# Will this change to a Trainium2 kernel pass its check?

The kernel runs 3 model parts in a row (beit, qwen317, starcoder3) on the 8 cores of one Trainium2 chip. It is written with Tile and Bass and kept as a source tree under src/, which a build step joins into one file. The check builds it, runs it in the instruction-level simulator with the race detector on, and compares the outputs with a reference. The source before the change passes.

## The change

~~~diff
--- a/src/beit/ln1.py
+++ b/src/beit/ln1.py
@@ -1,6 +1,6 @@
 from src.beit import fold, load
 from src.beit.config import FT, TILES
-from src.common import clock, stream
+from src.common import clock, consts, stream
 from src.common.counts import ROOT_LN1, STAT_LN1
 from src.common.kit import ACT, ADD, MUL, SUB
 SEMS = ("l_z", "l_st", "l_hn", "l_tr", "l_ev", "l_qk", "l_v", "l_qe", "l_ve")
@@ -45,6 +45,8 @@
         if i < TILES:
             nc.wait_ge(s["stat"], STAT_LN1 + i + 1)
             nc.activation(k.sb("b_rs")[:, i : i + 1], k.sb("b_mv")[:, i, 1:2], ACT.Sqrt, bias=k.sb("eps6")[:]).then_inc(s["root"], 1)
+        if i == 0:
+            consts.loads(k, nc, 1, 3)
         if i != 1 and i <= TILES:
             n = max(i - 1, 0)
             nc.wait_ge(s["l_tr"], n + 1)
--- a/src/beit/load.py
+++ b/src/beit/load.py
@@ -2,7 +2,7 @@
 from src.beit.config import ORDER, SLOT, TILES
 from src.common.consts import VECS, column
 from src.common.kit import ADD, MUL
-WQKV, BV, TOEP, WO, WUP, FILL, SMALL, WDOWN, END = 2, 8, 9, 10, 12, 13, 18, 25, 26
+WQKV, BV, TOEP, WO, WUP, SMALL, FILL, WDOWN, END = 2, 8, 9, 10, 12, 13, 20, 25, 26
 X = (0, 1, 5, 6, 7)
 SEMS = ("b_pre", "b_ga")
 MIXED = (("a_in", 80),)
@@ -16,18 +16,19 @@
     out.append((k.sb("b_toep")[:], bass.AP(bias[:, :].tensor, 0, [[1, 128], [1279, 2], [1, 1152]]), None))
     wo = rows(k, "beit_w_o")
     out += [(k.sb("b_wo")[:, j : j + 4, :], wo[:, j : j + 4, :], None) for j in (0, 4)]
-    out.append((k.sb("b_wup")[:], rows(k, "beit_w_up"), None))
-    assert len(out) == FILL
+    assert len(out) == WUP
     return out
 def loads(k, pid):
     x = k.ins["beit_x"]
-    out = [(k.sb(name)[:], k.ins[src][:].partition_broadcast(80), None) for name, src in (("b_bo", "beit_b_o"), ("b_lsa", "beit_ls_a"))]
+    out = [(k.sb("b_wup")[:], rows(k, "beit_w_up"), None)]
+    out += [(k.sb(name)[:], k.ins[src][:].partition_broadcast(80), None) for name, src in (("b_bo", "beit_b_o"), ("b_lsa", "beit_ls_a"))]
     for i in ORDER:
         a = SLOT[i]
         out.append((k.sb("b_xown")[a * 16 : (a + 1) * 16, :], x[bass.ds(pid * 16 + i * 128, 16), :], None))
-    out.append((k.sb("b_wdown")[:], rows(k, "beit_w_down"), MIXED))
-    assert len(out) == END - SMALL
+    assert len(out) == FILL - WUP
     return out
+def down_load(k):
+    return [(k.sb("b_wdown")[:], rows(k, "beit_w_down"), (("l_qe", 3 * TILES), ("l_ve", TILES)))]
 def by_eight(w):
     return w.rearrange("(p j) c -> p j c", j=8)
 def gains(k, engine):
--- a/src/beit/mlp.py
+++ b/src/beit/mlp.py
@@ -12,6 +12,7 @@
     if g == 0:
         clock.spin(k, 3, 10)
         stream.landed(k, nc, load.WUP)
+        nc.wait_ge(s["q_gain"], 2)
     nc.wait_ge(s[f"h_in{g}"], exchange.LANDED)
     for m in range(MT):
         if g:
--- a/src/beit/plan.py
+++ b/src/beit/plan.py
@@ -7,7 +7,7 @@
     folded, _ = stack(W1 + 35_328, ("b_wf", (128, 3, 8, 128), BF), ("b_bvb", (128, 128), F32), ("b_vrow", (1, 128), F32), ("b_one", (1, 128), F32),
                       ("b_kb", (128, 1), F32))
     weights2, _ = stack(ACTS + 40_960, ("b_p", (128, 3, 640), BF))
-    packs, _ = stack(ACTS + 55_296, ("vec_rows0", (128, 128), BF), ("vec_rows1", (128, 128), BF), ("vec_rows2", (128, 128), BF))
+    packs, _ = stack(ACTS + 55_296, ("vec_rows0", (128, 128), BF), ("vec_rows1", (128, 128), BF))
     first, _ = stack(ACTS, ("b_x", (128, 5, 1024), BF), ("b_hT", (128, 8, 640), BF))
     attn, end = stack(ACTS + 20_480, ("b_qT", (128, 2, 640), BF), ("b_kT", (128, 640), BF), ("b_v", (128, 5, 128), BF),
                       ("b_pT", (128, 2, 640), BF), ("b_mix", (128, 5, 128), BF), ("b_gb", (128, 2, 8), BF), ("b_g32", (128, 8), F32))
--- a/src/common/consts.py
+++ b/src/common/consts.py
@@ -7,7 +7,7 @@
 )
 WIDTH = tuple(sum(n for _, n in pack) for pack in PACKS)
 SEMS = ("c_pool", "c_d", "c_v0", "c_v1", "c_v2", "c_p")
-VECS = (7, 8, 9)
+VECS = (7, 8, 12)
 PLACE = ((3, 600), (2, 0), (2, 64))
 MASKED = -1e30
 def rows():
@@ -22,11 +22,12 @@
                 return k.sb(f"vecs{p}")[:, at + j : at + j + n]
             at += count
     raise KeyError(name)
-def loads(k, engine, p):
+def loads(k, engine, p, first=0, last=None):
     at = 0
-    for name, n in PACKS[p]:
+    for m, (name, n) in enumerate(PACKS[p]):
         src = k.ins[name][:].rearrange("(j f) -> j f", f=128)
-        engine.dma_start(out=k.sb(f"vec_rows{p}")[at : at + n, :], in_=src).then_inc(k.sem[f"c_v{p}"], 16)
+        if first <= m and (last is None or m < last):
+            engine.dma_start(out=k.sb(f"vec_rows{p}")[at : at + n, :], in_=src).then_inc(k.sem[f"c_v{p}"], 16)
         at += n
 def pool(k):
     nc, s = k.nc.gpsimd, k.sem["c_pool"]
@@ -44,7 +45,7 @@
 def turned(k, p):
     return k.bank_bf(PLACE[p][0])[:, PLACE[p][1] : PLACE[p][1] + WIDTH[p]]
 def vecs_dve(k, p):
-    k.nc.vector.wait_ge(k.sem["c_p"], 3 if p else 1)
+    k.nc.vector.wait_ge(k.sem["c_p"], p + 1)
     k.nc.vector.tensor_copy(k.sb(f"vecs{p}")[:], turned(k, p)).then_inc(k.sem["c_d"], 1)
 def dve_late(k):
     nc, s, ident = k.nc.vector, k.sem, k.sb("ident")
@@ -52,7 +53,7 @@
     nc.tensor_copy(k.sb("ident32")[:], ident[:]).then_inc(s["c_d"], 1)
     with k.nc.allow_low_precision("sums of zeros and one 1 are exact"):
         nc.tensor_reduce(k.sb("pick")[:], ident[:].rearrange("p (r q) -> p q r", q=16), axis=FREE, op=ADD).then_inc(s["c_d"], 1)
-    nc.wait_ge(s["c_d"], 11)
+    nc.wait_ge(s["c_d"], 10)
     nc.tensor_copy(k.sb("spread")[:, 112:128], k.sb("pick")[:]).then_inc(s["c_d"], 1)
 def pe(k, p):
     nc, s, n = k.nc.tensor, k.sem, WIDTH[p]
--- a/src/qwen/load.py
+++ b/src/qwen/load.py
@@ -1,25 +1,25 @@
-from src.beit.load import END as BEIT_END, FILL, MIXED, SMALL, rows
+from src.beit.load import END as BEIT_END, FILL, MIXED, WDOWN as BEIT_WDOWN, rows
 from src.common.kit import MUL
 WQ = FILL
 WKV = WQ + 1
-WO = BEIT_END + 2
-WDOWN = WO + 3
+WO = BEIT_END + 1
+WDOWN = WO + 4
 END = WDOWN + 6
-GATE_UP = (WKV + 2, WKV + 3, BEIT_END, BEIT_END + 1, WO + 1, WO + 2)
+GATE_UP = (WKV + 2, WKV + 3, BEIT_END, WO + 1, WO + 2, WO + 3)
 SEMS = ("q_small_in", "q_gain")
 def gate_up(k, c, n, credits):
     return k.sb("q_wgu")[:, c, :, n * 256 : (n + 1) * 256], rows(k, f"qwen317_w_{('gate', 'up')[n]}")[:, :, c * 256 : (c + 1) * 256], credits
 def first_loads(k):
     out = [(k.sb("q_wqkv")[:, :, lo : lo + n], rows(k, f"qwen317_w_{name}"), None) for name, lo, n in (("q", 0, 256), ("k", 256, 128), ("v", 384, 128))]
     out += [gate_up(k, 0, 0, None), gate_up(k, 0, 1, None)]
-    assert len(out) == SMALL - FILL
+    assert len(out) == BEIT_WDOWN - FILL
     return out
 def loads(k):
     normed, handed, joined = (("h_in1", 16),), (("y_in1", 16), ("ss_in1", 16)), (("h2_in0", 16),)
-    out = [gate_up(k, 1, 0, MIXED), gate_up(k, 1, 1, MIXED), (k.sb("q_wo")[:], rows(k, "qwen317_w_o"), normed),
+    out = [gate_up(k, 1, 0, MIXED), (k.sb("q_wo")[:], rows(k, "qwen317_w_o"), normed), gate_up(k, 1, 1, handed),
            gate_up(k, 2, 0, handed), gate_up(k, 2, 1, handed)]
     down = rows(k, "qwen317_w_down")
-    out += [(k.sb("q_wdown")[:, m, :], down[:, m, :], handed if m < 3 else joined) for m in range(6)]
+    out += [(k.sb("q_wdown")[:, m, :], down[:, m, :], handed if m < 2 else joined) for m in range(6)]
     assert len(out) == END - BEIT_END
     return out
 def small_sp(k):
@@ -30,10 +30,10 @@
         k.nc.sync.dma_start(out=k.sb("q_gnrow")[0:1, n * 128 : (n + 1) * 128], in_=k.ins[f"qwen317_g_{name}"][:].unsqueeze(0)).then_inc(s, 16)
 def gains_pe(k):
     k.nc.tensor.wait_ge(k.sem["q_small_in"], 64)
-    k.nc.tensor.matmul(k.bank(6)[:, 0:256], k.sb("ones")[0:1, :], k.sb("q_gnrow")[0:1, :], start=True, stop=True).then_inc(k.sem["q_gain"], 1)
+    k.nc.tensor.matmul(k.bank(2)[:, 256:512], k.sb("ones")[0:1, :], k.sb("q_gnrow")[0:1, :], start=True, stop=True).then_inc(k.sem["q_gain"], 1)
 def gains_dve(k):
     k.nc.vector.wait_ge(k.sem["q_gain"], 1)
-    k.nc.vector.tensor_copy(k.sb("q_gn")[:].rearrange("p n c -> p (n c)"), k.bank(6)[:, 0:256]).then_inc(k.sem["q_gain"], 1)
+    k.nc.vector.tensor_copy(k.sb("q_gn")[:].rearrange("p n c -> p (n c)"), k.bank(2)[:, 256:512]).then_inc(k.sem["q_gain"], 1)
 def tables_pool(k):
     nc, cs, gn, tab = k.nc.gpsimd, k.sb("q_cs"), k.sb("q_gn"), k.sb("q_tab")
     nc.wait_ge(k.sem["o_d"], 13)
--- a/src/qwen/plan.py
+++ b/src/qwen/plan.py
@@ -13,7 +13,7 @@
     attn2, _ = stack(W1, ("q_opart", (128, 2, 2048), BF))
     attn3, end = stack(ACTS + 45_568, ("b_hg", (128, 2, 256), BF), ("q_mixT", (128, 2, 2, 128), BF))
     attn4, end = stack(ACTS + 49_152, ("q_tab", (128, 2, 4, 3, 64), F32))
-    gains, _ = stack(ACTS + 56_064, ("q_gnrow", (1, 256), BF))
+    rows, _ = stack(W2 + 73_728, ("vec_rows2", (128, 128), BF), ("q_gnrow", (1, 256), BF))
     wide = [row for name in ("q_h_all", "q_h2_all") for row in stack(ACTS, (f"{name}0", (128, 8, 256), BF))[0] + stack(ACTS + 33_792, (f"{name}1", (128, 8, 256), BF))[0]]
     recv, _ = stack(ACTS + 4_096, ("q_recv_o", (128, 2, 2048), BF))
     recv2, _ = stack(W2, ("q_recv", (128, 2, 2048), BF))
@@ -24,5 +24,5 @@
                       *mlp.ROWS, ("r_sq", (128, 2, 256), F32), ("r_g", (128, 2, 384), F32), ("r_tok", (128, 2, 64), F32), ("r_rs", (128, 2, 16), F32),
                       ("s_mom", (128, 2, 48), F32), ("s_h", (128, 2, 384), BF))
     assert end <= ACTS + 58_880, end - ACTS
-    return weights + early + attn + attn2 + attn3 + attn4 + gains + recv + recv2 + wide + inputs + tok + part + acts
+    return weights + early + attn + attn2 + attn3 + attn4 + rows + recv + recv2 + wide + inputs + tok + part + acts
 
--- a/src/sections/first.py
+++ b/src/sections/first.py
@@ -18,9 +18,9 @@
     b_ln1.pe(k)
     b_attn.pe(k)
     consts.pe(k, 1)
+    b_oproj.pe(k)
     consts.pe(k, 2)
     q_load.gains_pe(k)
-    b_oproj.pe(k)
     b_mlp.up_pe(k, 0)
     b_mlp.down_pe(k, 0)
     b_mlp.down_pe(k, 1)
@@ -54,6 +54,7 @@
 def act(k):
     b_load.gains(k, k.nc.scalar)
     consts.loads(k, k.nc.scalar, 0)
+    consts.loads(k, k.nc.scalar, 1, 0, 3)
     b_ln1.act(k)
     b_attn.act(k)
     b_oproj.act(k)
@@ -88,11 +89,11 @@
     b_ln1.dve(k)
     b_attn.dve(k)
     consts.vecs_dve(k, 1)
-    consts.vecs_dve(k, 2)
     consts.dve_late(k)
     b_load.small_dve(k)
+    b_oproj.dve(k)
     q_load.gains_dve(k)
-    b_oproj.dve(k)
+    consts.vecs_dve(k, 2)
     b_mlp.down_dve(k, 0)
     b_mlp.down_dve(k, 1)
     for a in (0, 1):
@@ -125,8 +126,8 @@
 def pool(k):
     consts.pool(k)
     b_fold.scale_pool(k)
+    b_oproj.residual_pool(k)
     b_attn.pool(k)
-    b_oproj.residual_pool(k)
     b_oproj.pool(k)
     q_load.tables_pool(k)
     b_mlp.down_pool(k, 0)
@@ -145,10 +146,10 @@
     q_oproj.empty_pool(k, 1)
 def sp(k):
     stream.issue(k, b_load.first_loads(k), 0)
+    stream.issue(k, b_load.loads(k, k.nc.sync.partition_id()), b_load.WUP)
     stream.issue(k, q_load.first_loads(k), b_load.FILL)
-    consts.loads(k, k.nc.sync, 1)
+    stream.issue(k, b_load.down_load(k), b_load.WDOWN)
+    q_load.small_sp(k)
     consts.loads(k, k.nc.sync, 2)
-    q_load.small_sp(k)
-    stream.issue(k, b_load.loads(k, k.nc.sync.partition_id()), b_load.SMALL)
     stream.issue(k, q_load.loads(k), b_load.END, b_load.END)
 
~~~

## Review

The change moves DMA loads, PSUM banks, the rows tiles and several engine orders. This look asks where the first section orders its loads and engines, in src/sections/first.py.

~~~text
$ cat -n src/sections/first.py | sed -n '1,80p'
1	from src.beit import attn as b_attn
2	from src.beit import fold as b_fold
3	from src.beit import ln1 as b_ln1
4	from src.beit import load as b_load
5	from src.beit import mlp as b_mlp
6	from src.beit import oproj as b_oproj
7	from src.beit import tail as b_tail
8	from src.common import clock, consts, stream
9	from src.qwen import attn as q_attn
10	from src.qwen import load as q_load
11	from src.qwen import oproj as q_oproj
12	from src.qwen import qkv as q_qkv
13	def pe(k):
14	    k.nc.tensor.wait_ge(k.sem["c_pool"], 4)
15	    clock.spin(k, 3, 6)
16	    consts.pe(k, 0)
17	    clock.spin(k, 2, 3)
18	    b_ln1.pe(k)
19	    b_attn.pe(k)
20	    consts.pe(k, 1)
21	    consts.pe(k, 2)
22	    q_load.gains_pe(k)
23	    b_oproj.pe(k)
24	    b_mlp.up_pe(k, 0)
25	    b_mlp.down_pe(k, 0)
26	    b_mlp.down_pe(k, 1)
27	    b_mlp.up_pe(k, 1, lambda m: m % 2 and b_tail.reduce_pe(k, m // 2))
28	    b_tail.square_pe(k, 0)
29	    b_tail.square_pe(k, 1)
30	    b_mlp.down_pe(k, 2)
31	    q_qkv.pe(k, 0, 0, 16)
32	    q_qkv.pe(k, 1, 0, 8)
33	    q_attn.turn_pe(k, 0)
34	    q_qkv.pe(k, 1, 8, 12)
35	    q_attn.scores_pe(k, 0)
36	    q_qkv.pe(k, 1, 12, 16)
37	    b_mlp.down_pe(k, 3)
38	    q_attn.weights_pe(k, 0)
39	    q_attn.mix_pe(k, 0)
40	    q_oproj.pe(k, 0, 0, 2)
41	    q_attn.turn_pe(k, 1)
42	    q_oproj.pe(k, 0, 2, 4)
43	    q_attn.scores_pe(k, 1)
44	    b_mlp.down_pe(k, 4)
45	    q_attn.weights_pe(k, 1)
46	    q_attn.mix_pe(k, 1)
47	    q_oproj.sum_pe(k, 0)
48	    q_oproj.pe(k, 1, 0, 2)
49	    q_oproj.square_pe(k, 0)
50	    q_oproj.pe(k, 1, 2, 4)
51	    b_tail.late_pe(k)
52	    for a in range(5):
53	        b_tail.rows_pe(k, a)
54	def act(k):
55	    b_load.gains(k, k.nc.scalar)
56	    consts.loads(k, k.nc.scalar, 0)
57	    b_ln1.act(k)
58	    b_attn.act(k)
59	    b_oproj.act(k)
60	    b_mlp.up_act(k, 0)
61	    b_mlp.down_act(k, 0)
62	    b_mlp.down_act(k, 1)
63	    b_mlp.up_act(k, 1, 0, 2)
64	    b_tail.square_act(k, 0)
65	    b_mlp.up_act(k, 1, 2, 4)
66	    b_tail.square_act(k, 1)
67	    b_tail.square_out(k, 0)
68	    b_tail.square_out(k, 1)
69	    k.warm("Sqrt", 5)
70	    b_mlp.down_act(k, 2)
71	    q_qkv.root_act(k, 0)
72	    q_qkv.root_act(k, 1)
73	    q_qkv.empty_act(k, 0)
74	    q_attn.soft_act(k, 0)
75	    b_mlp.down_act(k, 3)
76	    q_qkv.empty_act(k, 1)
77	    q_oproj.empty_act(k, 0)
78	    q_attn.soft_act(k, 1)
79	    b_mlp.down_act(k, 4)
80	    k.warm("Sqrt", 2)
~~~

This look asks what order the vector, pool and sync engines follow in the second half of first.py.

~~~text
$ cat -n src/sections/first.py | sed -n '80,153p'
80	    k.warm("Sqrt", 2)
81	    q_oproj.rows_act(k, 0)
82	    q_oproj.empty_act(k, 1)
83	    for a in range(5):
84	        b_tail.rows_act(k, a)
85	def dve(k):
86	    consts.dve(k)
87	    b_ln1.zeros_dve(k)
88	    b_ln1.dve(k)
89	    b_attn.dve(k)
90	    consts.vecs_dve(k, 1)
91	    consts.vecs_dve(k, 2)
92	    consts.dve_late(k)
93	    b_load.small_dve(k)
94	    q_load.gains_dve(k)
95	    b_oproj.dve(k)
96	    b_mlp.down_dve(k, 0)
97	    b_mlp.down_dve(k, 1)
98	    for a in (0, 1):
99	        b_tail.reduce_dve(k, a)
100	        b_tail.gain_dve(k, a)
101	    b_mlp.down_dve(k, 2)
102	    q_qkv.order_dve(k, 0)
103	    q_qkv.order_dve(k, 1)
104	    q_qkv.root_dve(k, 0)
105	    q_qkv.root_dve(k, 1)
106	    q_qkv.rotate_dve(k, 0)
107	    q_attn.turn_dve(k, 0)
108	    q_attn.soft_dve(k, 0)
109	    q_attn.norm_dve(k, 0)
110	    q_attn.weights_dve(k, 0)
111	    q_attn.mix_dve(k, 0)
112	    b_mlp.down_dve(k, 3)
113	    q_qkv.rotate_dve(k, 1)
114	    q_oproj.empty_dve(k, 0)
115	    q_attn.turn_dve(k, 1)
116	    q_attn.soft_dve(k, 1)
117	    b_mlp.down_dve(k, 4)
118	    q_attn.norm_dve(k, 1)
119	    q_attn.weights_dve(k, 1)
120	    q_attn.mix_dve(k, 1)
121	    q_oproj.rows_dve(k, 0)
122	    q_oproj.norm_dve(k, 0)
123	    q_oproj.empty_dve(k, 1)
124	    b_tail.late_dve(k)
125	def pool(k):
126	    consts.pool(k)
127	    b_fold.scale_pool(k)
128	    b_attn.pool(k)
129	    b_oproj.residual_pool(k)
130	    b_oproj.pool(k)
131	    q_load.tables_pool(k)
132	    b_mlp.down_pool(k, 0)
133	    b_mlp.down_pool(k, 1)
134	    b_tail.early_pool(k, 0)
135	    b_tail.early_pool(k, 1)
136	    b_tail.square_pool(k, 0)
137	    b_tail.square_pool(k, 1)
138	    b_mlp.down_pool(k, 2)
139	    q_qkv.value_pool(k, 0)
140	    q_qkv.value_pool(k, 1)
141	    b_mlp.down_pool(k, 3)
142	    q_oproj.empty_pool(k, 0)
143	    b_mlp.down_pool(k, 4)
144	    q_oproj.norm_pool(k, 0)
145	    q_oproj.empty_pool(k, 1)
146	def sp(k):
147	    stream.issue(k, b_load.first_loads(k), 0)
148	    stream.issue(k, q_load.first_loads(k), b_load.FILL)
149	    consts.loads(k, k.nc.sync, 1)
150	    consts.loads(k, k.nc.sync, 2)
151	    q_load.small_sp(k)
152	    stream.issue(k, b_load.loads(k, k.nc.sync.partition_id()), b_load.SMALL)
153	    stream.issue(k, q_load.loads(k), b_load.END, b_load.END)
~~~

The second half showed small_dve before gains_dve, attn pool before residual_pool, and sync order at lines 146-153. In src/common/consts.py, what packs, semaphores and counts do loads, pe, vecs_dve and dve_late use?

~~~text
$ cat -n src/common/consts.py | sed -n '1,61p'
1	from concourse import mybir
2	from src.common.kit import ADD, BF, F32, FREE
3	PACKS = (
4	    (("beit_b_q", 1), ("beit_b_k", 1)),
5	    (("beit_g_m", 8), ("beit_b_m", 8), ("beit_b_up", 4), ("beit_b_down", 8), ("beit_ls_m", 8)),
6	    (("qwen317_g_a", 16), ("qwen317_g_m", 16), ("starcoder3_g_m", 24), ("starcoder3_b_m", 24), ("starcoder3_b_up", 6)),
7	)
8	WIDTH = tuple(sum(n for _, n in pack) for pack in PACKS)
9	SEMS = ("c_pool", "c_d", "c_v0", "c_v1", "c_v2", "c_p")
10	VECS = (7, 8, 9)
11	PLACE = ((3, 600), (2, 0), (2, 64))
12	MASKED = -1e30
13	def rows():
14	    return [("ident", (128, 128), BF), ("flip", (128, 128), BF), ("pick", (128, 16), BF), ("spread", (128, 240), BF), ("ident32", (128, 128), F32), ("ones", (128, 128), BF),
15	            *((f"vecs{p}", (128, w), F32) for p, w in enumerate(WIDTH)),
16	            ("mask", (128, 128), BF), ("warm", (128, 8), F32), ("ones32", (128, 1), F32), ("twos32", (128, 1), F32), ("eps6", (128, 1), F32), ("eps5", (128, 1), F32)]
17	def column(k, name, j, n=1):
18	    for p, pack in enumerate(PACKS):
19	        at = 0
20	        for other, count in pack:
21	            if other == name:
22	                return k.sb(f"vecs{p}")[:, at + j : at + j + n]
23	            at += count
24	    raise KeyError(name)
25	def loads(k, engine, p):
26	    at = 0
27	    for name, n in PACKS[p]:
28	        src = k.ins[name][:].rearrange("(j f) -> j f", f=128)
29	        engine.dma_start(out=k.sb(f"vec_rows{p}")[at : at + n, :], in_=src).then_inc(k.sem[f"c_v{p}"], 16)
30	        at += n
31	def pool(k):
32	    nc, s = k.nc.gpsimd, k.sem["c_pool"]
33	    for name in ("ident", "flip", "mask"):
34	        nc.memset(k.sb(name)[:], 0.0).then_inc(s, 1)
35	    differ, least = mybir.AluOpType.not_equal, mybir.AluOpType.is_ge
36	    for n, (name, step, base, op, fill) in enumerate((("ident", -1, 0, differ, 1.0), ("flip", 1, -127, differ, 1.0), ("mask", -1, 0, least, MASKED))):
37	        t = k.sb(name)[:]
38	        nc.wait_ge(s, n + 1)
39	        nc.affine_select(out=t, in_=t, pattern=[[step, 128]], compare_op=op, fill=fill, base=base, channel_multiplier=1).then_inc(s, 1)
40	def dve(k):
41	    nc, s = k.nc.vector, k.sem
42	    for name, value in (("eps6", 1e-6), ("eps5", 1e-5), ("ones", 1.0), ("ones32", 1.0), ("twos32", 2.0), ("spread", 0.0)):
43	        nc.memset(k.sb(name)[:], value).then_inc(s["c_d"], 1)
44	def turned(k, p):
45	    return k.bank_bf(PLACE[p][0])[:, PLACE[p][1] : PLACE[p][1] + WIDTH[p]]
46	def vecs_dve(k, p):
47	    k.nc.vector.wait_ge(k.sem["c_p"], 3 if p else 1)
48	    k.nc.vector.tensor_copy(k.sb(f"vecs{p}")[:], turned(k, p)).then_inc(k.sem["c_d"], 1)
49	def dve_late(k):
50	    nc, s, ident = k.nc.vector, k.sem, k.sb("ident")
51	    nc.wait_ge(s["c_pool"], 4)
52	    nc.tensor_copy(k.sb("ident32")[:], ident[:]).then_inc(s["c_d"], 1)
53	    with k.nc.allow_low_precision("sums of zeros and one 1 are exact"):
54	        nc.tensor_reduce(k.sb("pick")[:], ident[:].rearrange("p (r q) -> p q r", q=16), axis=FREE, op=ADD).then_inc(s["c_d"], 1)
55	    nc.wait_ge(s["c_d"], 11)
56	    nc.tensor_copy(k.sb("spread")[:, 112:128], k.sb("pick")[:]).then_inc(s["c_d"], 1)
57	def pe(k, p):
58	    nc, s, n = k.nc.tensor, k.sem, WIDTH[p]
59	    nc.wait_ge(s["c_pool"], 4)
60	    nc.wait_ge(s[f"c_v{p}"], 16 * len(PACKS[p]))
61	    nc.transpose(turned(k, p), k.sb(f"vec_rows{p}")[0:n, :], k.sb("ident")[0:n, 0:n]).then_inc(s["c_p"], 1)
~~~

consts.py shows c_d rising by 6 memsets, then one per copy, and vecs2 reading bank 2 at columns 64 onward. Who waits for VECS, c_d, c_p, c_v, q_gain or q_small_in in src?

~~~text
$ grep -rnE 'VECS|"c_d"|"c_p"|c_v|q_gain|q_small_in|gains_(pe|dve)|vec_rows|q_gnrow|"vecs' src
src/qwen/plan.py:16:    gains, _ = stack(ACTS + 56_064, ("q_gnrow", (1, 256), BF))
src/qwen/load.py:9:SEMS = ("q_small_in", "q_gain")
src/qwen/load.py:26:    s = k.sem["q_small_in"]
src/qwen/load.py:30:        k.nc.sync.dma_start(out=k.sb("q_gnrow")[0:1, n * 128 : (n + 1) * 128], in_=k.ins[f"qwen317_g_{name}"][:].unsqueeze(0)).then_inc(s, 16)
src/qwen/load.py:31:def gains_pe(k):
src/qwen/load.py:32:    k.nc.tensor.wait_ge(k.sem["q_small_in"], 64)
src/qwen/load.py:33:    k.nc.tensor.matmul(k.bank(6)[:, 0:256], k.sb("ones")[0:1, :], k.sb("q_gnrow")[0:1, :], start=True, stop=True).then_inc(k.sem["q_gain"], 1)
src/qwen/load.py:34:def gains_dve(k):
src/qwen/load.py:35:    k.nc.vector.wait_ge(k.sem["q_gain"], 1)
src/qwen/load.py:36:    k.nc.vector.tensor_copy(k.sb("q_gn")[:].rearrange("p n c -> p (n c)"), k.bank(6)[:, 0:256]).then_inc(k.sem["q_gain"], 1)
src/qwen/load.py:40:    nc.wait_ge(k.sem["q_gain"], 2)
src/sections/first.py:22:    q_load.gains_pe(k)
src/sections/first.py:94:    q_load.gains_dve(k)
src/common/consts.py:9:SEMS = ("c_pool", "c_d", "c_v0", "c_v1", "c_v2", "c_p")
src/common/consts.py:10:VECS = (7, 8, 9)
src/common/consts.py:15:            *((f"vecs{p}", (128, w), F32) for p, w in enumerate(WIDTH)),
src/common/consts.py:22:                return k.sb(f"vecs{p}")[:, at + j : at + j + n]
src/common/consts.py:29:        engine.dma_start(out=k.sb(f"vec_rows{p}")[at : at + n, :], in_=src).then_inc(k.sem[f"c_v{p}"], 16)
src/common/consts.py:43:        nc.memset(k.sb(name)[:], value).then_inc(s["c_d"], 1)
src/common/consts.py:47:    k.nc.vector.wait_ge(k.sem["c_p"], 3 if p else 1)
src/common/consts.py:48:    k.nc.vector.tensor_copy(k.sb(f"vecs{p}")[:], turned(k, p)).then_inc(k.sem["c_d"], 1)
src/common/consts.py:52:    nc.tensor_copy(k.sb("ident32")[:], ident[:]).then_inc(s["c_d"], 1)
src/common/consts.py:54:        nc.tensor_reduce(k.sb("pick")[:], ident[:].rearrange("p (r q) -> p q r", q=16), axis=FREE, op=ADD).then_inc(s["c_d"], 1)
src/common/consts.py:55:    nc.wait_ge(s["c_d"], 11)
src/common/consts.py:56:    nc.tensor_copy(k.sb("spread")[:, 112:128], k.sb("pick")[:]).then_inc(s["c_d"], 1)
src/common/consts.py:60:    nc.wait_ge(s[f"c_v{p}"], 16 * len(PACKS[p]))
src/common/consts.py:61:    nc.transpose(turned(k, p), k.sb(f"vec_rows{p}")[0:n, :], k.sb("ident")[0:n, 0:n]).then_inc(s["c_p"], 1)
src/beit/plan.py:10:    packs, _ = stack(ACTS + 55_296, ("vec_rows0", (128, 128), BF), ("vec_rows1", (128, 128), BF), ("vec_rows2", (128, 128), BF))
src/beit/fold.py:4:from src.common.consts import VECS, column
src/beit/fold.py:48:    nc.wait_ge(s["c_d"], VECS[0])
src/beit/load.py:3:from src.common.consts import VECS, column
src/beit/load.py:40:    nc.wait_ge(k.sem["c_d"], VECS[1])
~~~

The grep found waits on c_d only in consts.py line 55, fold.py line 48 and load.py line 40, and q_gain waits at qwen load.py 35 and 40. The new indices work out as up weights 12, small rows 13 to 19, qwen 20 to 24 and down weights 25. Where does src/beit/plan.py place the tiles those earlier loads fill?

~~~text
$ cat -n src/beit/plan.py | sed -n '1,28p'
1	from src.common.arena import stack
2	from src.common.kit import BF, F32
3	from src.common.layout import ACTS, TAIL, W1
4	def plan():
5	    weights, _ = stack(W1, ("b_toep", (128, 2, 1152), BF), ("b_wqkv", (128, 3, 8, 128), BF), ("b_wo", (128, 8, 1024), BF),
6	                       ("b_wup", (128, 8, 512), BF), ("b_wdown", (128, 4, 1024), BF))
7	    folded, _ = stack(W1 + 35_328, ("b_wf", (128, 3, 8, 128), BF), ("b_bvb", (128, 128), F32), ("b_vrow", (1, 128), F32), ("b_one", (1, 128), F32),
8	                      ("b_kb", (128, 1), F32))
9	    weights2, _ = stack(ACTS + 40_960, ("b_p", (128, 3, 640), BF))
10	    packs, _ = stack(ACTS + 55_296, ("vec_rows0", (128, 128), BF), ("vec_rows1", (128, 128), BF), ("vec_rows2", (128, 128), BF))
11	    first, _ = stack(ACTS, ("b_x", (128, 5, 1024), BF), ("b_hT", (128, 8, 640), BF))
12	    attn, end = stack(ACTS + 20_480, ("b_qT", (128, 2, 640), BF), ("b_kT", (128, 640), BF), ("b_v", (128, 5, 128), BF),
13	                      ("b_pT", (128, 2, 640), BF), ("b_mix", (128, 5, 128), BF), ("b_gb", (128, 2, 8), BF), ("b_g32", (128, 8), F32))
14	    assert end <= ACTS + 30_720
15	    ring, _ = stack(ACTS + 30_720, ("b_h", (128, 5, 1024), BF))
16	    mlp, end = stack(ACTS, ("b_h2T_all0", (128, 8, 8, 32), BF), ("b_h2T_all1", (128, 8, 8, 48), BF), ("b_recv", (128, 5, 1024), BF), ("b_part", (128, 5, 1024), BF),
17	                     ("b_hidT1", (128, 4, 384), BF), ("b_hidT0", (128, 4, 256), BF), ("b_h2", (80, 1024), BF), ("b_h2T0", (128, 8, 32), BF), ("b_h2T1", (128, 8, 48), BF),
18	                     ("b_ylate", (128, 3, 8, 16), F32))
19	    assert end <= ACTS + 40_960
20	    scaled = stack(ACTS + 55_296, ("b_h2s0", (128, 8, 32), F32))[0] + stack(ACTS + 56_832, ("b_h2s1", (128, 8, 48), F32))[0]
21	    keep, end = stack(ACTS + 40_960, ("b_x1", (80, 1024), F32), ("b_xb", (80, 1024), F32), ("b_bo", (80, 1024), BF),
22	                      ("b_lsa", (80, 1024), BF), ("b_mixo", (80, 1024), BF), ("b_mixT", (128, 8, 80), BF), ("b_bv", (128, 128), BF),
23	                      ("b_xown", (80, 1024), BF), ("b_bn", (128, 5, 2, 6), F32), ("b_mv", (128, 5, 2), F32), ("b_rs", (128, 5), F32),
24	                      ("b_nmax", (128, 10), F32), ("b_sum", (128, 10), F32), ("b_rec", (128, 10), F32), ("b_q8", (128, 1), F32),
25	                      ("b_bdl", (128, 8), F32), ("b_lsmT", (128, 8), F32), ("b_xbT", (128, 5, 8, 16), F32), ("b_y0T", (128, 5, 128), BF),
26	                      ("b_ytmp", (128, 2, 8, 16), F32), ("b_ysq", (128, 2, 128), BF), ("b_y0", (128, 5, 128), BF))
27	    assert end <= TAIL, end - ACTS
28	    return weights + weights2 + packs + folded + first + attn + ring + mlp + scaled + keep
~~~

After the change the loads that sp issues through stream.issue behind b_load.first_loads carry the indices 12 to 36. This look asks which offsets src/qwen/plan.py gives to q_wdown, q_wgu and the rows that move.

~~~text
$ cat -n src/qwen/plan.py | sed -n '1,27p'
1	from src.common import mlp
2	from src.common.arena import stack
3	from src.common.kit import BF, F32
4	from src.common.layout import ACTS, TAIL, W1, W2
5	def plan():
6	    weights, end = stack(W2, ("q_wqkv", (128, 16, 512), BF), ("q_wo", (128, 2, 2048), BF), ("q_wgu", (128, 3, 16, 512), BF), ("q_wdown", (128, 6, 2048), BF))
7	    assert end == ACTS
8	    early, end = stack(TAIL, ("q_ss", (16, 2), F32), ("q_ss_all", (128, 2), F32), ("q_cs", (128, 2, 2, 64), BF), ("q_gn", (128, 2, 128), BF))
9	    attn, end = stack(W1, ("q_hT0", (128, 16, 128), BF), ("q_hT1", (128, 16, 128), BF), ("q_un", (128, 2, 512), F32), ("q_rope", (128, 4, 3, 64), F32),
10	                      ("q_qk", (128, 2, 3, 128), BF), ("q_qkT", (128, 2, 3, 128), BF), ("q_junk", (128, 3, 128), BF), ("q_v", (128, 2, 128), BF), ("q_p", (128, 2, 2, 256), BF),
11	                      ("q_pT", (128, 2, 4, 128), BF), ("q_small", (128, 64), F32))
12	    assert end <= W1 + 27_136
13	    attn2, _ = stack(W1, ("q_opart", (128, 2, 2048), BF))
14	    attn3, end = stack(ACTS + 45_568, ("b_hg", (128, 2, 256), BF), ("q_mixT", (128, 2, 2, 128), BF))
15	    attn4, end = stack(ACTS + 49_152, ("q_tab", (128, 2, 4, 3, 64), F32))
16	    gains, _ = stack(ACTS + 56_064, ("q_gnrow", (1, 256), BF))
17	    wide = [row for name in ("q_h_all", "q_h2_all") for row in stack(ACTS, (f"{name}0", (128, 8, 256), BF))[0] + stack(ACTS + 33_792, (f"{name}1", (128, 8, 256), BF))[0]]
18	    recv, _ = stack(ACTS + 4_096, ("q_recv_o", (128, 2, 2048), BF))
19	    recv2, _ = stack(W2, ("q_recv", (128, 2, 2048), BF))
20	    inputs = stack(ACTS + 20_480, ("q_hx0", (128, 16, 128), BF))[0] + stack(ACTS + 26_624, ("q_hx1", (128, 16, 128), BF))[0]
21	    tok, _ = stack(TAIL + 64, ("m_tok", (128, 2, 256), BF))
22	    part, _ = stack(ACTS + 12_288, ("q_part", (128, 2, 2048), BF))
23	    acts, end = stack(ACTS + 40_960, ("q_x1T", (128, 2, 256), F32), ("q_h2T", (128, 2, 256), BF), ("q_y1T", (128, 2, 384), BF), ("q_y1", (128, 2, 256), BF),
24	                      *mlp.ROWS, ("r_sq", (128, 2, 256), F32), ("r_g", (128, 2, 384), F32), ("r_tok", (128, 2, 64), F32), ("r_rs", (128, 2, 16), F32),
25	                      ("s_mom", (128, 2, 48), F32), ("s_h", (128, 2, 384), BF))
26	    assert end <= ACTS + 58_880, end - ACTS
27	    return weights + early + attn + attn2 + attn3 + attn4 + gains + recv + recv2 + wide + inputs + tok + part + acts
~~~

b_x1 and b_p both start at ACTS+40960, and b_wdown shares b_wf. This look asks how src/beit/ln1.py orders the activation engine and where l_qe and l_ve are incremented.

~~~text
$ cat -n src/beit/ln1.py | sed -n '1,80p'
1	from src.beit import fold, load
2	from src.beit.config import FT, TILES
3	from src.common import clock, stream
4	from src.common.counts import ROOT_LN1, STAT_LN1
5	from src.common.kit import ACT, ADD, MUL, SUB
6	SEMS = ("l_z", "l_st", "l_hn", "l_tr", "l_ev", "l_qk", "l_v", "l_qe", "l_ve")
7	def dve(k):
8	    nc, s = k.nc.vector, k.sem
9	    x, bn, mv = k.sb("b_x"), k.sb("b_bn"), k.sb("b_mv")
10	    for i in range(TILES + 4):
11	        if i < TILES:
12	            stream.landed(k, nc, load.X[i])
13	            for c in range(2):
14	                nc.bn_stats(out=bn[:, i, c, :], in_=x[:, i, c * 512 : (c + 1) * 512]).then_inc(s["l_st"], 1)
15	            nc.wait_ge(s["l_st"], 2 * i + 2)
16	            nc.bn_aggr(out=mv[:, i, :], in_=bn[:, i, :, :]).then_inc(s["stat"], 1)
17	        if i == 0:
18	            fold.first_dve(k)
19	            normalize(k, 0)
20	        if 2 <= i <= TILES:
21	            normalize(k, i - 1)
22	        if i == 3:
23	            fold.bias_dve(k)
24	        if i == 4:
25	            fold.value_dve(k)
26	        if i >= 4:
27	            n = i - 4
28	            nc.wait_ge(s["l_v"], n + 1)
29	            if n == 0:
30	                nc.wait_ge(s["w_d"], 5)
31	            nc.tensor_tensor(k.sb("b_v")[:, n, :], k.bank(6 + n % 2)[:, 0:128], k.sb("b_bvb")[:], ADD).then_inc(s["l_ve"], 1)
32	def normalize(k, n):
33	    nc, s, rs = k.nc.vector, k.sem, k.sb("b_rs")[:, n : n + 1]
34	    nc.wait_ge(s["root"], ROOT_LN1 + n + 1)
35	    nc.reciprocal(rs, rs).then_inc(s["flip"], 1)
36	    nc.wait_ge(s["flip"], ROOT_LN1 + n + 1)
37	    nc.tensor_scalar(k.sb("b_h")[:, n, :], k.sb("b_x")[:, n, :], k.sb("b_mv")[:, n, 0:1], rs, SUB, MUL).then_inc(s["l_hn"], 1)
38	def zeros_dve(k):
39	    for head in range(2):
40	        other = slice(64 - head * 64, 128 - head * 64)
41	        k.nc.vector.memset(k.sb("b_qT")[other, head, :], 0.0).then_inc(k.sem["l_z"], 1)
42	def act(k):
43	    nc, s, hT = k.nc.scalar, k.sem, k.sb("b_hT")
44	    for i in range(TILES + 3):
45	        if i < TILES:
46	            nc.wait_ge(s["stat"], STAT_LN1 + i + 1)
47	            nc.activation(k.sb("b_rs")[:, i : i + 1], k.sb("b_mv")[:, i, 1:2], ACT.Sqrt, bias=k.sb("eps6")[:]).then_inc(s["root"], 1)
48	        if i != 1 and i <= TILES:
49	            n = max(i - 1, 0)
50	            nc.wait_ge(s["l_tr"], n + 1)
51	            nc.activation(hT[:, :, n * 128 : (n + 1) * 128], k.bank_bf(n % 2).rearrange("p (j t) -> p j t", j=FT), ACT.Copy).then_inc(s["l_ev"], 1)
52	        if i == 1:
53	            fold.scale_act(k)
54	        if i >= 3:
55	            n = i - 3
56	            ps, at = k.bank(4 + n % 2), slice(n * 128, (n + 1) * 128)
57	            nc.wait_ge(s["l_qk"], 2 * n + 2)
58	            if n == 0:
59	                nc.wait_ge(s["w_d"], 3)
60	            for head in range(2):
61	                own = slice(head * 64, head * 64 + 64)
62	                nc.activation(k.sb("b_qT")[own, head, at], ps[own, 0:128], ACT.Identity, bias=k.sb("b_q8")[own], scale=0.125).then_inc(s["l_qe"], 1)
63	            nc.activation(k.sb("b_kT")[:, at], ps[:, 128:256], ACT.Identity, bias=k.sb("b_kb")[:]).then_inc(s["l_qe"], 1)
64	def pe(k):
65	    nc, s, h, hT, w = k.nc.tensor, k.sem, k.sb("b_h"), k.sb("b_hT"), k.sb("b_wf")
66	    for i in range(TILES + 1):
67	        if i < TILES:
68	            nc.wait_ge(s["l_hn"], i + 1)
69	            if i >= 2:
70	                nc.wait_ge(s["l_ev"], i - 1)
71	            for j in range(FT):
72	                t = nc.transpose(k.bank_bf(i % 2)[:, j * 128 : (j + 1) * 128], h[:, i, j::FT], k.sb("ident")[:])
73	            t.then_inc(s["l_tr"], 1)
74	        if i == 0:
75	            fold.bias_pe(k)
76	            clock.spin(k, 2, 4)
77	        if i == 3:
78	            fold.value_pe(k)
79	        if i >= 1:
80	            n = i - 1
~~~

From W2, q_wqkv, q_wo and q_wgu take 16384+8192+49152=73728 bytes, so vec_rows2 and q_gnrow share bytes with row 0 of q_wdown. Bank 2 loses an order: vecs2 is copied after q_gain 2. Which banks does src/beit/mlp.py use, and when?

~~~text
$ cat -n src/beit/mlp.py | sed -n '1,61p'
1	from src.beit import load
2	from src.beit.config import EARLY, FT, GROUPS, MT, TILES
3	from src.beit.oproj import RESIDUAL
4	from src.common import clock, exchange, stream
5	from src.common.consts import column
6	from src.common.kit import ACT
7	SEMS = ("u_m", "u_g", "d_o", "d_ed", "d_ea", "d_sent")
8	REMOTE = ("d_in0", "d_in1", "d_in2")
9	PAIR = (4, 6, 6, 6, 6)
10	def up_pe(k, g, after=lambda m: None):
11	    nc, s, (lo, hi) = k.nc.tensor, k.sem, GROUPS[g]
12	    if g == 0:
13	        clock.spin(k, 3, 10)
14	        stream.landed(k, nc, load.WUP)
15	    nc.wait_ge(s[f"h_in{g}"], exchange.LANDED)
16	    for m in range(MT):
17	        if g:
18	            nc.wait_ge(s["u_g"], m + 1)
19	        for j in range(FT):
20	            rhs = k.sb(f"b_h2T_all{g}")[:, :, j, :].rearrange("p r (a q) -> p a r q", q=16)
21	            mm = nc.matmul(k.bank(m)[:, 0 : (hi - lo) * 128], k.sb("b_wup")[:, j, m * 128 : (m + 1) * 128], rhs, start=j == 0, stop=j == FT - 1)
22	        mm.then_inc(s["u_m"], 1)
23	        after(m)
24	def up_act(k, g, m0=0, m1=MT):
25	    nc, s, (lo, hi) = k.nc.scalar, k.sem, GROUPS[g]
26	    for m in range(m0, m1):
27	        nc.wait_ge(s["u_m"], MT * g + m + 1)
28	        nc.activation(k.sb(f"b_hidT{g}")[:, m, :], k.bank(m)[:, 0 : (hi - lo) * 128], ACT.Gelu_apprx_tanh, bias=column(k, "beit_b_up", m)).then_inc(s["u_g"], 1)
29	def down_pe(k, a):
30	    nc, s = k.nc.tensor, k.sem
31	    g = int(a >= EARLY)
32	    t = a - GROUPS[g][0]
33	    if a == 0:
34	        stream.landed(k, nc, load.WDOWN)
35	        nc.wait_ge(s["o_d"], RESIDUAL + 2 * TILES)
36	    for n, (beit, qwen) in enumerate((("d_ed", "x_ed"), ("d_ea", "x_ea"))):
37	        if a >= EARLY:
38	            nc.wait_ge(s[beit], a)
39	        if a == TILES - 1:
40	            nc.wait_ge(s[qwen], 2)
41	        for m in range(MT):
42	            if n == 0 and t == 0:
43	                nc.wait_ge(s["u_g"], MT * g + m + 1)
44	            mm = nc.matmul(k.bank(PAIR[a] + n), k.sb(f"b_hidT{g}")[:, m, t * 128 : (t + 1) * 128], k.sb("b_wdown")[:, m, n * 512 : (n + 1) * 512], start=m == 0, stop=m == MT - 1)
45	        mm.then_inc(s["d_o"], 1)
46	def down_dve(k, a):
47	    nc, s = k.nc.vector, k.sem
48	    if a == 0:
49	        nc.wait_ge(s["a_sent"], exchange.SENT * TILES)
50	    nc.wait_ge(s["d_o"], 2 * a + 1)
51	    nc.tensor_copy(k.sb("b_part")[:, a, 0:512], k.bank(PAIR[a])).then_inc(s["d_ed"], 1)
52	def down_act(k, a):
53	    nc, s = k.nc.scalar, k.sem
54	    if a == 0:
55	        nc.wait_ge(s["a_sent"], exchange.SENT * TILES)
56	    nc.wait_ge(s["d_o"], 2 * a + 2)
57	    nc.activation(k.sb("b_part")[:, a, 512:1024], k.bank(PAIR[a] + 1), ACT.Copy).then_inc(s["d_ea"], 1)
58	def down_pool(k, a):
59	    k.nc.gpsimd.wait_ge(k.sem["d_ed"], a + 1)
60	    k.nc.gpsimd.wait_ge(k.sem["d_ea"], a + 1)
61	    exchange.scatter(k, k.sb("b_recv")[:, a, :], k.sb("b_part")[:, a, :], "R (S q) f -> S (R q) f", f"d_in{min(a, EARLY)}", "d_sent")
~~~

mlp.py line 21 writes bank m, so m=2 writes bank 2, and the changed wait is met by the gains copy that stands before the vecs2 copy. The residual on the pool engine moves ahead of attention. This look asks which tiles src/beit/oproj.py writes and which banks, counts and waits it uses on each engine.

~~~text
$ cat -n src/beit/oproj.py | sed -n '1,80p'
1	from src.beit import load
2	from src.beit.config import FT, GROUPS, OWN, TILES
3	from src.common import clock, exchange, stream
4	from src.common.consts import column
5	from src.common.counts import ROOT_LN2, STAT_LN2
6	from src.common.kit import ACT, ADD, MUL, SUB
7	SEMS = ("o_p", "o_d", "o_a", "o_xb", "h_sent")
8	RESIDUAL = 19
9	QUARTERS, QUARTER = 4, 256
10	REMOTE = ("h_in0", "h_in1")
11	HALF = FT // 2
12	def pe(k):
13	    nc, s, ident, mixo, h2 = k.nc.tensor, k.sem, k.sb("ident"), k.sb("b_mixo"), k.sb("b_h2")
14	    clock.spin(k, 5, 10)
15	    nc.wait_ge(s["a_in"], exchange.LANDED * TILES)
16	    turn(nc, (k.bank_bf(0), k.bank_bf(1)), mixo, ident, s["o_p"])
17	    nc.wait_ge(s["o_d"], 1)
18	    nc.wait_ge(s["o_a"], 1)
19	    for n in range(QUARTERS):
20	        for j in range(FT):
21	            if n == 0 and j % HALF == 0:
22	                stream.landed(k, nc, load.WO + j // HALF)
23	            mm = nc.matmul(quarter(k, n), k.sb("b_mixT")[:, j, :], k.sb("b_wo")[:, j, n * QUARTER : (n + 1) * QUARTER], start=j == 0, stop=j == FT - 1)
24	        mm.then_inc(s["o_p"], 1)
25	    turn(nc, (k.bank_bf(4), k.bank_bf(5)), h2, ident, s["o_p"], ((s["o_d"], 15), (s["o_a"], 2)))
26	    nc.wait_ge(s["o_d"], 12)
27	    for j in range(FT):
28	        t = nc.transpose(k.bank(6 + j // HALF)[:, j % HALF * OWN : (j % HALF + 1) * OWN], k.sb("b_x1")[:, j * 128 : (j + 1) * 128], k.sb("ident32")[0:OWN, 0:OWN])
29	        if j % HALF == HALF - 1:
30	            t.then_inc(s["o_p"], 1)
31	def quarter(k, n):
32	    return k.bank(n)[0:OWN, 0:QUARTER]
33	def residual_pool(k):
34	    nc, s, xb = k.nc.gpsimd, k.sem["o_xb"], k.sb("b_xb")
35	    nc.wait_ge(k.sem["l_ve"], TILES)
36	    for n in range(7):
37	        stream.landed(k, nc, load.SMALL + n)
38	    nc.tensor_tensor(xb[:], k.sb("b_bo")[:], k.sb("b_lsa")[:], MUL).then_inc(s, 1)
39	    nc.wait_ge(s, 1)
40	    nc.tensor_tensor(xb[:], xb[:], k.sb("b_xown")[:], ADD).then_inc(s, 1)
41	def turn(nc, banks, src, ident, done, ready=None):
42	    for j in range(FT):
43	        if ready and j % HALF == 0:
44	            nc.wait_ge(*ready[j // HALF])
45	        t = nc.transpose(banks[j // HALF][:, j % HALF * OWN : (j % HALF + 1) * OWN], src[:, j * 128 : (j + 1) * 128], ident[0:OWN, 0:OWN])
46	        if j % HALF == HALF - 1:
47	            t.then_inc(done, 1)
48	def dve(k):
49	    nc, s, x1, xb = k.nc.vector, k.sem, k.sb("b_x1"), k.sb("b_xb")
50	    bn, mv, rs = k.sb("b_bn")[0:OWN], k.sb("b_mv")[0:OWN], k.sb("b_rs")[0:OWN]
51	    nc.wait_ge(s["o_p"], 1)
52	    nc.tensor_copy(k.sb("b_mixT")[:, 0:HALF, :], k.bank_bf(0)[:, 0 : HALF * OWN].rearrange("p (j t) -> p j t", t=OWN)).then_inc(s["o_d"], 1)
53	    nc.wait_ge(s["o_xb"], 2)
54	    for n in range(QUARTERS):
55	        at = slice(n * QUARTER, (n + 1) * QUARTER)
56	        nc.wait_ge(s["o_p"], 3 + n)
57	        nc.tensor_tensor(x1[:, at], quarter(k, n), k.sb("b_lsa")[:, at], MUL).then_inc(s["o_d"], 1)
58	        nc.wait_ge(s["o_d"], 3 * n + 2)
59	        nc.tensor_tensor(x1[:, at], x1[:, at], xb[:, at], ADD).then_inc(s["o_d"], 1)
60	        nc.wait_ge(s["o_d"], 3 * n + 3)
61	        nc.bn_stats(out=bn[:, n // 2, n % 2, :], in_=x1[:, at]).then_inc(s["o_d"], 1)
62	    nc.wait_ge(s["o_d"], 13)
63	    nc.bn_aggr(out=mv[:, 0, :], in_=bn[:, 0:2, :, :].rearrange("p a b c -> p (a b) c")).then_inc(s["stat"], 1)
64	    nc.wait_ge(s["root"], ROOT_LN2 + 1)
65	    nc.reciprocal(rs[:, 0:1], rs[:, 0:1]).then_inc(s["flip"], 1)
66	    nc.wait_ge(s["flip"], ROOT_LN2 + 1)
67	    nc.scalar_tensor_tensor(rs[:, 1:2], mv[:, 0, 0:1], -1.0, rs[:, 0:1], MUL, MUL).then_inc(s["o_d"], 1)
68	    nc.tensor_scalar(k.sb("b_h2")[:, 0:512], x1[:, 0:512], mv[:, 0, 0:1], rs[:, 0:1], SUB, MUL).then_inc(s["o_d"], 1)
69	    nc.wait_ge(s["o_p"], 8)
70	    turned = k.bank_bf(4, 2).rearrange("p (h x) -> p h x", h=2)[:, :, 0 : HALF * OWN].rearrange("p h (j t) -> p h j t", t=OWN)
71	    for g, (lo, hi) in enumerate(GROUPS):
72	        n = 16 * (hi - lo)
73	        tmp, out = (k.sb(f"b_h2{name}{g}")[:].rearrange("p (h j) t -> p h j t", h=2) for name in ("s", "T"))
74	        gain, bias = (column(k, f"beit_{name}_m", 0, FT).rearrange("p (h j) -> p h j", h=2).unsqueeze(3).to_broadcast([128, 2, HALF, n]) for name in ("g", "b"))
75	        nc.tensor_tensor(tmp, turned[:, :, :, 16 * lo : 16 * hi], gain, MUL).then_inc(s["o_d"], 1)
76	        nc.wait_ge(s["o_d"], 16 + 2 * g)
77	        nc.tensor_tensor(out, tmp, bias, ADD).then_inc(s["o_d"], 1)
78	    for h in range(2):
79	        nc.wait_ge(s["o_p"], 9 + h)
80	        src = k.bank(6 + h)[:, 0 : HALF * OWN].rearrange("p (j a q) -> p a j q", j=HALF, q=16)
~~~

Memory writes of residual_pool go to b_xb alone, clear of b_p. This look asks how act and pool in src/beit/oproj.py end, and which counts gate the h exchange.

~~~text
$ cat -n src/beit/oproj.py | sed -n '78,96p'
78	    for h in range(2):
79	        nc.wait_ge(s["o_p"], 9 + h)
80	        src = k.bank(6 + h)[:, 0 : HALF * OWN].rearrange("p (j a q) -> p a j q", j=HALF, q=16)
81	        out = k.sb("b_xbT")[:, :, h * HALF : (h + 1) * HALF, :]
82	        for a in range(TILES):
83	            bias = k.sb("b_bdl")[:, h * HALF : (h + 1) * HALF].unsqueeze(2).to_broadcast([128, HALF, 16])
84	            nc.tensor_tensor(out[:, a, :, :], src[:, a, :, :], bias, ADD).then_inc(s["o_d"], 1)
85	def act(k):
86	    nc, s = k.nc.scalar, k.sem
87	    nc.wait_ge(s["o_p"], 2)
88	    nc.activation(k.sb("b_mixT")[:, HALF:FT, :], k.bank_bf(1)[:, 0 : HALF * OWN].rearrange("p (j t) -> p j t", t=OWN), ACT.Copy).then_inc(s["o_a"], 1)
89	    nc.wait_ge(s["stat"], STAT_LN2 + 1)
90	    nc.activation(k.sb("b_rs")[0:OWN, 0:1], k.sb("b_mv")[0:OWN, 0, 1:2], ACT.Sqrt, bias=k.sb("eps6")[0:OWN]).then_inc(s["root"], 1)
91	    nc.wait_ge(s["o_d"], 14)
92	    nc.activation(k.sb("b_h2")[:, 512:1024], k.sb("b_x1")[:, 512:1024], ACT.Identity, bias=k.sb("b_rs")[0:OWN, 1:2], scale=k.sb("b_rs")[0:OWN, 0:1]).then_inc(s["o_a"], 1)
93	def pool(k):
94	    for g in range(2):
95	        k.nc.gpsimd.wait_ge(k.sem["o_d"], 17 + 2 * g)
96	        exchange.spread(k, k.sb(f"b_h2T_all{g}")[:], k.sb(f"b_h2T{g}")[:], "R p j t -> S p R j t", f"h_in{g}", "h_sent")
~~~

h_in0 is sent by oproj pool after o_d 17, which b_oproj.dve raises before gains_dve and the vecs2 copy, so it does not order that copy. This look asks, in src/beit/tail.py, who sends y_in1 and ss_in1.

~~~text
$ cat -n src/beit/tail.py | sed -n '1,77p'
1	from src.beit.config import EARLY, FT, ORDER, TILES
2	from src.common import exchange, rows
3	from src.common.consts import column
4	from src.common.kit import ACT, ADD, MUL
5	SEMS = ("t_p", "t_d", "t_a", "t_g", "y_sent")
6	REMOTE = ("y_in0", "y_in1", "ss_in0", "ss_in1", "y0_in")
7	def reduce_pe(k, a):
8	    nc, s = k.nc.tensor, k.sem
9	    nc.wait_ge(s[f"d_in{a}"], exchange.LANDED)
10	    nc.wait_ge(s["d_ea" if a else "d_ed"], 1)
11	    rows.add_up(k, k.bank(4 + a), k.sb("b_recv")[:, a, :], FT).then_inc(s["t_p"], 1)
12	def late_pe(k):
13	    nc, s = k.nc.tensor, k.sem
14	    nc.wait_ge(s["d_in2"], (TILES - EARLY) * exchange.LANDED)
15	    nc.wait_ge(s["q_un"], 1)
16	    for a in range(EARLY, TILES):
17	        mm = rows.add_up(k, k.bank(0)[:, (a - EARLY) * 128 : (a - EARLY + 1) * 128], k.sb("b_recv")[:, a, :], FT)
18	    mm.then_inc(s["t_p"], 1)
19	def late_dve(k):
20	    nc, s, n = k.nc.vector, k.sem, TILES - EARLY
21	    nc.wait_ge(s["t_p"], 5)
22	    scale = k.sb("b_lsmT")[:].unsqueeze(1).unsqueeze(3).to_broadcast([128, n, FT, 16])
23	    nc.tensor_tensor(k.sb("b_ylate")[:], k.bank(0)[:, 0 : n * 128].rearrange("p (a j q) -> p a j q", a=n, q=16), scale, MUL).then_inc(s["t_d"], 1)
24	    nc.wait_ge(s["t_d"], 5)
25	    out = k.sb("b_y0T")[:, EARLY:TILES, :].rearrange("p a (j q) -> p a j q", q=16)
26	    nc.tensor_tensor(out, k.sb("b_ylate")[:], k.sb("b_xbT")[:, EARLY:TILES, :, :], ADD).then_inc(s["t_d"], 1)
27	def reduce_dve(k, a):
28	    nc, s, tmp = k.nc.vector, k.sem, k.sb("b_ytmp")[:, a, :, :]
29	    nc.wait_ge(s["t_p"], a + 1)
30	    scale = k.sb("b_lsmT")[:].unsqueeze(2).to_broadcast([128, FT, 16])
31	    nc.tensor_tensor(tmp, k.bank(4 + a)[:, 0:128].rearrange("p (j q) -> p j q", q=16), scale, MUL).then_inc(s["t_d"], 1)
32	    nc.wait_ge(s["t_d"], 2 * a + 1)
33	    nc.tensor_tensor(k.sb("b_y0T")[:, a, :], tmp.rearrange("p j q -> p (j q)"), k.sb("b_xbT")[:, a, :, :].rearrange("p j q -> p (j q)"), ADD).then_inc(s["t_d"], 1)
34	def square_act(k, a):
35	    nc, s = k.nc.scalar, k.sem
36	    nc.wait_ge(s["t_d"], 2 * a + 2)
37	    nc.activation(k.sb("b_ysq")[:, a, :], k.sb("b_y0T")[:, a, :], ACT.Square).then_inc(s["t_a"], 1)
38	def square_pe(k, a):
39	    nc, s = k.nc.tensor, k.sem
40	    nc.wait_ge(s["t_a"], a + 1)
41	    for j in range(FT):
42	        mm = nc.matmul(k.bank(4 + a)[0:16, 0:1], k.sb("b_ysq")[:, a, j * 16 : (j + 1) * 16], k.sb("ones")[:, 0:1], start=j == 0, stop=j == FT - 1)
43	    mm.then_inc(s["t_p"], 1)
44	def square_out(k, a):
45	    nc, s = k.nc.scalar, k.sem
46	    nc.wait_ge(s["t_p"], a + 3)
47	    nc.activation(k.sb("q_ss")[:, a : a + 1], k.bank(4 + a)[0:16, 0:1], ACT.Copy).then_inc(s["t_a"], 1)
48	def gain_dve(k, a):
49	    nc, s = k.nc.vector, k.sem
50	    nc.wait_ge(s["t_d"], 2 * a + 2)
51	    out = k.sb("b_hg")[:, a, :].rearrange("p (n c) -> p n c", n=2)
52	    for n in range(2):
53	        op = nc.tensor_tensor(rows.tiles(out[:, n, :]), rows.tiles(k.sb("b_y0T")[:, a, :]), rows.each_token(column(k, "qwen317_g_a", 8 * n, 8), 8), MUL)
54	    op.then_inc(s["t_g"], 1)
55	def early_pool(k, a):
56	    k.nc.gpsimd.wait_ge(k.sem["t_g"], a + 1)
57	    exchange.spread(k, k.sb(f"q_h_all{a}")[:], k.sb("b_hg")[:, a, :], "R p t -> S p R t", f"y_in{a}", "y_sent")
58	def square_pool(k, a):
59	    k.nc.gpsimd.wait_ge(k.sem["t_a"], a + 3)
60	    exchange.spread(k, k.sb("q_ss_all")[:, a : a + 1], k.sb("q_ss")[:, a : a + 1], "R q c -> S (R q) c", f"ss_in{a}", "y_sent")
61	def rows_pe(k, a):
62	    nc, s = k.nc.tensor, k.sem
63	    nc.wait_ge(s["t_d"], 2 * a + 2 if a < EARLY else 6)
64	    nc.wait_ge(s["q_un"], 2)
65	    if a >= 2:
66	        nc.wait_ge(s["t_a"], a + 3)
67	    nc.transpose(k.bank_bf(1 + a % 2)[:, 0:128], k.sb("b_y0T")[:, a, :], k.sb("ident")[:]).then_inc(s["t_p"], 1)
68	def rows_act(k, a):
69	    nc, s = k.nc.scalar, k.sem
70	    nc.wait_ge(s["t_p"], a + 6)
71	    nc.activation(k.sb("b_y0")[:, a, :], k.bank_bf(1 + a % 2)[:, 0:128], ACT.Copy).then_inc(s["t_a"], 1)
72	def rows_pool(k):
73	    def place(a):
74	        tile = k.y0_all[ORDER[a] * 128 : ORDER[a] * 128 + 128, :]
75	        return lambda rank: tile[16 * rank : 16 * rank + 16, :].rearrange("q (j f) -> j q f", j=FT)
76	    k.nc.gpsimd.wait_ge(k.sem["t_a"], 9)
77	    exchange.to_first(k, [(place(a), k.sb("b_y0")[:, a, :]) for a in range(TILES)], "y0_in")
~~~

tail.py's y_in1 follows this core's up_pe through d_in. This look asks how ln1.pe ends: which banks l_qk and l_v follow.

~~~text
$ cat -n src/beit/ln1.py | sed -n '78,95p'
78	            fold.value_pe(k)
79	        if i >= 1:
80	            n = i - 1
81	            if n == 0:
82	                nc.wait_ge(s["w_pool"], FT - len(fold.ON_ACT))
83	                nc.wait_ge(s["w_act"], len(fold.ON_ACT))
84	            nc.wait_ge(s["l_ev"], n + 1)
85	            if n >= 2:
86	                nc.wait_ge(s["l_qe"], 3 * (n - 1))
87	            at = slice(n * 128, (n + 1) * 128)
88	            for m in range(3):
89	                if n >= 2 and m == 2:
90	                    nc.wait_ge(s["l_ve"], n - 1)
91	                for j in range(FT):
92	                    wj, hj = w[:, m, j, :], hT[:, j, at]
93	                    out = k.bank(6 + n % 2)[:, 0:128] if m == 2 else k.bank(4 + n % 2)[:, m * 128 : (m + 1) * 128]
94	                    mm = nc.matmul(out, hj if m == 2 else wj, wj if m == 2 else hj, start=j == 0, stop=j == FT - 1)
95	                mm.then_inc(s["l_v" if m == 2 else "l_qk"], 1)
~~~

ln1.py lines 78-95 showed the readers of b_wf counted by l_qk and l_v. The open question for the run is whether the vecs2 copy and the up matmul in bank 2 are reported.

## Verdict

1. The change delays pack 2 and the gains past b_oproj, moves the gains to bank 2, reorders loads and moves rows onto q_wdown.
2. b_wdown shares bytes with b_wf, b_bvb and b_kb. Credits l_qe 15 and l_ve 5 (ln1.py 31, 62, 63) follow their last readers. Closed.
3. vec_rows2 and q_gnrow lie on q_wdown row 0. Its load waits for y_in1, which follows reduce_pe (tail.py 9-11), behind both PE reads. Closed.
4. residual_pool writes b_xb at ACTS+45056; b_p ends at ACTS+44800. Its seven loads carry no credit. dve_late's count is 6+4=10. Closed.
5. PE writes pack 2 into bank 2 after o_d 15 (oproj.py 25), past the quarter reads. Closed.
6. Before, vecs_dve(2) preceded b_oproj.dve on the vector engine, so the o_d waits covered its read of bank 2. Now the vector engine runs gains_dve, whose copy raises q_gain to 2, and then the vecs2 copy, which raises c_d alone. up_pe(0) waits for q_gain 2, WUP and h_in0. h_in0 is sent after o_d 17 (oproj.py 95), which the vector engine raises before either copy. Neither orders the vecs2 read of bytes 128 to 300 before the m=2 matmul (mlp.py 21), which writes bytes 0 to 1024 of bank 2. This hazard weighs most: likely timing is safe, but nothing orders the pair, so the detector should report it.

Forecast: data race.

## The check

~~~text
tile_stack_beit_qwen317_starcoder3.py: 37 modules, 1760 lines
E   concourse.bass_interp.WorkerRaceCondition: Worker process crashed during simulation: 1 (exit code 1), 2 (exit code 1), 3 (exit code 1), 4 (exit code 1), 5 (exit code 1), 6 (exit code 1), 7 (exit code 1), 8 (exit code 1)
E   Worker 1 raised bass_rust.PsumBankConflict: PSUM bank conflict (core 0): PE WRITE(psum_all) and the earlier DVE READ(psum_all) both use PSUM bank 2, partitions 0-31, and nothing orders them: the earlier instruction is DVE instruction #112 and engine PE is only synchronized with DVE instructions through #111. Two engines may not access one 2048-byte PSUM bank within the same 32-partition quadrant at the same time, reads included and whether or not their bytes overlap (here partitions 0-127 on DVE and 0-127 on PE): the bank is one single-ported RAM per partition and the hardware does not arbitrate. On trn2 the NEFF runs to completion and NRT reports TRAINIUM_NC_ERROR_TYPE_PSUM_COLLISION (NRT_EXEC_COMPLETED_WITH_ERR, code 1004), a colliding read can return corrupted data and a colliding Activation or DVE write is mostly dropped; measured for every pairing of a PE write, an Activation read or write and a DVE read or write in one block, clean across quadrants and across banks. Order the two with a semaphore wait, or put them on different banks. (neuron-cc's scheduler fences such pairs
E   Prior Instruction I-2441 : DVE TensorCopy wait:S[c_p]>=3 out=[dt.float32@timed_kernel/vecs2_103_set:[[86, 128], [1, 86]]] in=[dt.bfloat16@psum_all_set+2112:[[8192, 128], [1, 86]]]  update:S[c_d]++1 layer=timed_kernel
E   Current Instruction I-1174 :  PE Matmult out=[dt.float32@psum_all_set+1024:[[4096, 128], [1, 256]]] in=[dt.bfloat16@timed_kernel/b_h2T_all0_133_set:[[2048, 128], [16, 2], [256, 8], [1, 16]], dt.bfloat16@timed_kernel/b_wup_113_set+256:[[4096, 128], [1, 128]]] start_tensor_calc=True stop_tensor_calc=False tile_size=(128, 128) tile_position=(0, 0)  layer=timed_kernel
E   Prior READ AP: PhysicalAccessPattern(ap=[[8192, 128], [1, 86]], offset=2112, dtype=dt.bfloat16, dynamic_ap_info=None, memref='psum_all', memsetref='psum_all_set', shape_register=None, bass_ap=None)
E   Current WRITE AP: PhysicalAccessPattern(ap=[[4096, 128], [1, 256]], offset=1024, dtype=dt.float32, dynamic_ap_info=None, memref='psum_all', memsetref='psum_all_set', shape_register=None, bass_ap=None)
E   Prior Instruction Traceback:
E     File "test_sim_stack_beit_qwen317_starcoder3.py", line 1161, in test_tile_stack_beit_qwen317_starcoder3
E       _rtest()
E     File "test_sim_stack_beit_qwen317_starcoder3.py", line 867, in test_tile_stack_beit_qwen317_starcoder3
E       _ret = tile_stack_beit_qwen317_starcoder3_kernel(tc, ins, outs)
E     File "src/main.py:60, in tile_stack_beit_qwen317_starcoder3_kernel
E       sections_first__dve(k)
E     File "src/sections/first.py:96, in sections_first__dve
E       common_consts__vecs_dve(k, 2)
E     File "src/common/consts.py:49, in common_consts__vecs_dve
E       k.nc.vector.tensor_copy(k.sb(f"vecs{p}")[:], common_consts__turned(k, p)).then_inc(k.sem["c_d"], 1)
E   Current Instruction Traceback:
E     File "test_sim_stack_beit_qwen317_starcoder3.py", line 1161, in test_tile_stack_beit_qwen317_starcoder3
E       _rtest()
E     File "test_sim_stack_beit_qwen317_starcoder3.py", line 867, in test_tile_stack_beit_qwen317_starcoder3
E       _ret = tile_stack_beit_qwen317_starcoder3_kernel(tc, ins, outs)
E     File "src/main.py:56, in tile_stack_beit_qwen317_starcoder3_kernel
E       sections_first__pe(k)
E     File "src/sections/first.py:24, in sections_first__pe
E       beit_mlp__up_pe(k, 0)
E     File "src/beit/mlp.py:22, in beit_mlp__up_pe
E       mm = nc.matmul(k.bank(m)[:, 0 : (hi - lo) * 128], k.sb("b_wup")[:, j, m * 128 : (m + 1) * 128], rhs, start=j == 0, stop=j == beit_config__FT - 1)
E   (The other workers' errors are in this exception's `raised`, and on stderr.)
1 failed
~~~

## Finding the cause

The run showed the conflict that was forecast: the vecs2 copy reads bank 2 and the up matmul writes it with no order between them. This patch is to find out whether a wait for the last c_d count orders the pair and whether the check then passes.

PsumBankConflict on bank 2: the PE Matmult of up_pe (src/beit/mlp.py line 22, m=2) writes it, while DVE instruction #112, the vecs2 TensorCopy (src/common/consts.py line 49, called from src/sections/first.py line 96), reads it, and PE is synchronized with DVE through #111. The vector engine runs gains_dve first, which raises q_gain to 2, then vecs_dve(2), which raises c_d. The added line nc.wait_ge(s["q_gain"], 2) therefore covers the gains copy and not the vecs2 copy behind it. Before the change the vecs2 copy stood ahead of b_oproj.dve. The c_d count of the vecs2 copy is 6 memsets + vecs0 + vecs1 + 3 of dve_late + vecs2 = 12 = VECS[2]. The gains copy is earlier on the same engine, so that count covers both reads.

~~~diff
--- a/src/beit/mlp.py
+++ b/src/beit/mlp.py
@@ -2,7 +2,7 @@
 from src.beit.config import EARLY, FT, GROUPS, MT, TILES
 from src.beit.oproj import RESIDUAL
 from src.common import clock, exchange, stream
-from src.common.consts import column
+from src.common.consts import VECS, column
 from src.common.kit import ACT
 SEMS = ("u_m", "u_g", "d_o", "d_ed", "d_ea", "d_sent")
 REMOTE = ("d_in0", "d_in1", "d_in2")
@@ -12,7 +12,7 @@
     if g == 0:
         clock.spin(k, 3, 10)
         stream.landed(k, nc, load.WUP)
-        nc.wait_ge(s["q_gain"], 2)
+        nc.wait_ge(s["c_d"], VECS[2])
     nc.wait_ge(s[f"h_in{g}"], exchange.LANDED)
     for m in range(MT):
         if g:
~~~

The bank 2 conflict should be gone, since c_d 12 follows both vector copies and waits on nothing that up_pe produces, so no deadlock is expected. The kernel likely passes; the residual doubt is a second unordered pair that the first report hid.

~~~text
tile_stack_beit_qwen317_starcoder3.py: 37 modules, 1760 lines
Relative error of output 0 in the simulator: 3.366e-03
Relative error of output 1 in the simulator: 4.791e-03
Relative error of output 2 in the simulator: 5.373e-03
1 passed
~~~

The fix was run again with one part left out at a time (lines of the changed kernel):
- src/beit/mlp.py:5: needed; without it: E   NameError: name 'VECS' is not defined
- src/beit/mlp.py:15: needed; without it: E   concourse.bass_interp.WorkerRaceCondition: Worker process crashed during simulation: 2 (exit code 1), 3 (exit code 1), 5 (exit code 1), 6 (exit code 1), 7 (exit code 1), 8 (exit code 1)

## Why

In src/sections/first.py the change puts the vecs2 copy after gains_dve on the vector engine. The gains copy raises q_gain to 2; the vecs2 copy behind it reads bank 2 and raises c_d to 12. The q_gain wait added to up_pe in src/beit/mlp.py leaves that read uncovered when the m=2 matmul writes bank 2. The first run named this pair in a PsumBankConflict: PE was synchronized with DVE through #111, and the copy is #112. With c_d 12 in place of q_gain 2 the check passed; with that line left out it ended in a WorkerRaceCondition, whose printed line names no bank.

In these versions bank 2 stayed clean where the tensor engine, before its up matmuls, waited for a count raised by the vecs2 copy or a later vector instruction, and conflicted where the added wait named the gains copy ahead of it.

Read before the verdict: src/sections/first.py:1-80, src/sections/first.py:80-153, src/common/consts.py:1-61, src/beit/plan.py:1-28, src/qwen/plan.py:1-27, src/beit/ln1.py:1-80, src/beit/mlp.py:1-61, src/beit/oproj.py:1-80, src/beit/oproj.py:78-96, src/beit/tail.py:1-77, src/beit/ln1.py:78-95.
